# Will this change to a Trainium2 kernel pass its check?

The kernel runs 3 model parts in a row (persimmon, moonl, qwen317) on the 8 cores of one Trainium2 chip. It is written with Tile and Bass and kept as a source tree under src/, which a build step joins into one file. The check builds it, runs it in the instruction-level simulator with the race detector on, and compares the outputs with a reference. The source before the change passes.

## The change

~~~diff
--- a/src/common/exchange.py
+++ b/src/common/exchange.py
@@ -1,6 +1,4 @@
 from contextlib import contextmanager
-from concourse import mybir
-from concourse.replica_groups import get_cc_xor_peer_info
 CORES = 8
 ALL = [list(range(CORES))]
 class Exchange:
@@ -20,21 +18,6 @@
         self.send(dst, src, rearrange="R (S i) n -> S (R i) n")
     def gather(self, dst, src):
         self.send(dst, src, repeat="R p k i -> S p R k i")
-    def gather_rows(self, dst, src):
-        self.send(dst, src, repeat="R p n -> S R p n")
     def stack_rows(self, dst, src):
         self.send(dst, src, repeat="R p n -> S (R p) n")
-    def to_first(self, dst, src):
-        sem = self.call.sems[self.used]
-        self.used += 1
-        for arm in self.job.tc.SwitchCoreId([mybir.EngineType.Pool], n=128):
-            rank = arm.logical % CORES
-            first = arm.logical - rank
-            if rank:
-                peer = get_cc_xor_peer_info(arm.logical, rank)
-                to = dict(pid=peer.peer_pid, routing_id=peer.peer_routing_id, dma_engine_mask=peer.peer_dma_mask)
-                self.call.remote_dma(dst(rank), src, remote_sem=sem, **to)
-            else:
-                masks = [get_cc_xor_peer_info(first + r, r).peer_dma_mask for r in range(1, CORES)]
-                self.call.wait_inc(sem, sum(m.bit_count() for m in masks), acquire=[dst(r) for r in range(1, CORES)])
 
--- a/src/common/tables.py
+++ b/src/common/tables.py
@@ -29,7 +29,7 @@
 def vectors(job, names):
     m, at, first = job.mem, 0, {}
     job.touch(m.vec_rows)
-    batch = Batch(job, job.sp, "vectors_landed")
+    batch = Batch(job, job.act, "vectors_landed")
     for name in names:
         src = job.ins[name]
         n = src.shape[0] // P
--- a/src/moonl/plan.py
+++ b/src/moonl/plan.py
@@ -50,6 +50,10 @@
     put("qt", (128, 384), F32, 135424, (7, 7))
     put("qx", (128, 384), F32, 136960, (7, 7))
     put("qraw", (128, 384), BF16, 138496, (7, 7))
+    put("yrows0", (48, 1536), BF16, 103424, (10, 11))
+    put("yrows1", (32, 1536), BF16, 177152, (10, 11))
+    for t in range(5):
+        put(f"leaf{t}", (128, 1536), BF16, 90112 + 3072 * (t - 3) if t > 2 else 139264 + 3072 * t, (10, 11) if t > 2 else (11, 11))
     for i in range(2):
         put(f"turn2_{i}", (128, 5, 128), F32, 124160 + 2560 * i, (7, 7))
         put(f"silu{i}", (128, 384), F32, 134144 + 1536 * i, (9, 9))
--- a/src/moonl/tail.py
+++ b/src/moonl/tail.py
@@ -1,15 +1,15 @@
 from src.common.fold import fold
 from src.common.order import hold
-from src.moonl.config import HALVES, TILES, WIDTH, rows
+from src.moonl.config import HALVES, WIDTH, rows
 def rows_out(job, half, banks):
     m, n = job.mem, rows(half)
-    out, res = getattr(m, f"rows{half}"), getattr(m, f"res2{half}")
+    out, res = getattr(m, f"yrows{half}"), getattr(m, f"res2{half}")
     received = [getattr(m, f"recv{t}")[:, :WIDTH] for t in HALVES[half]]
     job.touch(res)
     marks, read = fold(job, received, n, WIDTH, banks, res[:], out[:n, :])
     job.result([out, *(getattr(m, f"recv{t}") for t in HALVES[half])], [*marks, read])
-def store(job, half, source):
-    out = job.outs[1].rearrange("(t r i) d -> r t i d", t=TILES, r=8)
-    for j, t in enumerate(HALVES[half]):
-        job.sp.dma_start(out[:, t], source[:, 16 * j : 16 * j + 16, :])
+def store(job, t):
+    leaf, at = getattr(job.mem, f"leaf{t}"), 16 * (t % 3)
+    job.exchange.stack_rows(leaf[:], getattr(job.mem, f"yrows{t // 3}")[at : at + 16, :])
+    job.sp.dma_start(job.outs[1][128 * t : 128 * t + 128, :], leaf[:])
 
--- a/src/persimmon/opening.py
+++ b/src/persimmon/opening.py
@@ -20,8 +20,6 @@
         plan.load_rows(job, self.rows)
         job.act.preload_act_table_set("natural_log_exp_and_others")
         norms.constants(job)
-        plan.load_weights(job)
-        plan.load_bias_rows(job)
         job.v_marks, job.qkT_marks = [None] * 6, [None] * 6
         self.rotation, self.sets, self.full, self.flipped = Rotation(job), {}, {}, {}
     def norm(self, half):
@@ -31,11 +29,15 @@
             norm_in.columns(job)
         job.pe_ready = job.tables_ready
         norm_in.flip_half(job, half, normed, m.banks[4:6] if half else m.banks[6:8])
-    def spread(self):
+    def spread(self, vectors):
+        tables.vectors(self.job, vectors)
         spread_rows(self.job, self.rows.landed(), self.mem.banks[2:4])
         turn_tables(self.job)
     def arrange(self, half):
         marks = norm_in.arrange(self.job, half)
+        if half:
+            plan.load_weights(self.job, marks[-2:])
+            plan.load_bias_rows(self.job)
         self.flipped.update(dict.fromkeys(range(3 * half, 3 * half + 3), marks))
     def banks(self, t):
         return (self.mem.banks[7], self.mem.banks[6]) if t == 5 else (self.mem.banks[t % 3], self.mem.banks[3 + t % 3])
@@ -58,8 +60,7 @@
                 self.finish(t - 1)
             if t > 1:
                 self.flip(t - 2, 6 + t % 2)
-    def close(self, vectors, bank):
-        tables.vectors(self.job, vectors)
+    def close(self, bank):
         tables.columns(self.job, self.mem.banks[bank])
         self.job.result([self.mem.hT], [self.sets[5].flipped])
 
--- a/src/persimmon/plan.py
+++ b/src/persimmon/plan.py
@@ -54,6 +54,8 @@
     put("flipped1", (128, 16, 48), BF16, 195072, (0, 4))
     put("rows0", (48, 2048), BF16, 196608, (0, 11))
     put("rows1", (48, 2048), BF16, 200704, (0, 11))
+    for t in range(6):
+        put(f"page{t}", (128, 2048), BF16, 4096 * t, (10, 11))
     put("table16", (128, 560), BF16, 204800, (0, 11))
     put("vec_cols", (128, 128), F32, 205920, (0, 11))
     put("bias_rows", (33, 2048), BF16, 206432, (0, 7))
@@ -81,11 +83,11 @@
         at += src.shape[1]
     for j, n in enumerate(("cos", "sin")):
         batch.load(m.angles[:, j], ins[f"persimmon_{n}"].rearrange("(t p) c -> p t c", p=128))
-def load_weights(job):
+def load_weights(job, after):
     m, ins, load = job.mem, job.ins, job.stream.load
     job.touch(m.wo, m.wup, m.wdn)
     wo = ins["persimmon_w_o"].rearrange("(k p) c -> p k c", p=128)
-    job.wo_marks = [load(m.wo[:, k, :], wo[:, k, :]) for k in range(2)]
+    job.wo_marks = [load(m.wo[:, k, :], wo[:, k, :], after) for k in range(2)]
     wup = ins["persimmon_w_up"].rearrange("(k p) c -> p k c", p=128)
     job.wup_marks = [load(m.wup[:, 4 * k : 4 * k + 4, :], wup[:, 4 * k : 4 * k + 4, :]) for k in range(4)]
     wdn = ins["persimmon_w_down"].rearrange("(k p) c -> p k c", p=128)
--- a/src/persimmon/tail.py
+++ b/src/persimmon/tail.py
@@ -1,6 +1,6 @@
 from src.common.fold import fold
 from src.common.order import hold
-from src.persimmon.config import HALVES, TILES, WIDTH
+from src.persimmon.config import HALVES, WIDTH
 ROWS = 48
 def rows_out(job, half, banks):
     m = job.mem
@@ -12,8 +12,8 @@
     marks, read = fold(job, received, ROWS, WIDTH, banks, res, rows, bias)
     job.result([rows, *received], [*marks, read])
     return marks
-def store(job, half, source):
-    out = job.outs[0].rearrange("(t r i) d -> r t i d", t=TILES, r=8)
-    for j, t in enumerate(HALVES[half]):
-        job.sp.dma_start(out[:, t], source[:, 16 * j : 16 * j + 16, :])
+def store(job, t):
+    page, rows = getattr(job.mem, f"page{t}"), getattr(job.mem, f"rows{t // 3}")
+    job.exchange.stack_rows(page[:], rows[16 * (t % 3) : 16 * (t % 3) + 16, :])
+    job.sp.dma_start(job.outs[0][128 * t : 128 * t + 128, :], page[:])
 
--- a/src/qwen317/plan.py
+++ b/src/qwen317/plan.py
@@ -19,21 +19,21 @@
     put("angles3", (32, 2, 64), BF16, 206944, (8, 11))
     put("turn3", (32, 2, 2, 128), F32, 207200, (8, 11))
     put("pick", (32, 2), F32, 209248, (8, 11))
-    put("x3", (16, 2048), F32, 0, (11, 11))
-    put("h3", (16, 2048), BF16, 8192, (11, 11))
-    put("h3T", (128, 16, 32), BF16, 23424, (11, 11))
-    put("qk3", (32, 2, 128), F32, 12800, (11, 11))
-    put("v3", (32, 128), F32, 13824, (11, 11))
-    put("turned3", (32, 2, 128), F32, 14336, (11, 11))
-    put("crossed3", (32, 2, 128), F32, 15360, (11, 11))
-    put("junk3", (32, 128), F32, 16384, (11, 11))
-    put("qkr3", (32, 2, 128), BF16, 16896, (11, 11))
-    put("stats3", (32, 16), F32, 17408, (11, 11))
-    put("p3", (32, 512), BF16, 17472, (11, 11))
-    put("mix3", (32, 128), F32, 18496, (11, 11))
-    put("mixr3", (32, 128), BF16, 19008, (11, 11))
-    put("mixT3", (128, 32), BF16, 19264, (11, 11))
-    put("y3", (16, 2048), BF16, 19328, (11, 11))
+    put("x3", (16, 2048), BF16, 173056, (11, 11))
+    put("h3", (16, 2048), BF16, 122880, (11, 11))
+    put("y3", (16, 2048), BF16, 126976, (11, 11))
+    put("h3T", (128, 16, 32), BF16, 131072, (11, 11))
+    put("qk3", (32, 2, 128), F32, 132096, (11, 11))
+    put("v3", (32, 128), F32, 133120, (11, 11))
+    put("turned3", (32, 2, 128), F32, 133632, (11, 11))
+    put("crossed3", (32, 2, 128), F32, 134656, (11, 11))
+    put("junk3", (32, 128), F32, 135680, (11, 11))
+    put("qkr3", (32, 2, 128), BF16, 136192, (11, 11))
+    put("stats3", (32, 16), F32, 136704, (11, 11))
+    put("p3", (32, 512), BF16, 136768, (11, 11))
+    put("mix3", (32, 128), F32, 137792, (11, 11))
+    put("mixr3", (32, 128), BF16, 138304, (11, 11))
+    put("mixT3", (128, 32), BF16, 138560, (11, 11))
 def load_keys(job, parts, after):
     m = job.mem
     job.touch(m.kcache)
--- a/src/schedule.py
+++ b/src/schedule.py
@@ -1,4 +1,3 @@
-from src.common.arena import BF16
 from src.common.attend import advance, finish
 from src.common.warm import keep
 from src.moonl import attention as m_attention
@@ -36,7 +35,7 @@
             opening.norm(1)
         x.gather(m.first1[:], m.flipped1[:])
         with job.section():
-            opening.spread()
+            opening.spread(p_plan.VECTORS + m_plan.VECTORS + q_plan.VECTORS)
             opening.projections()
             steps = p_attention.begin(job).tiles(range(6), sender(job))
             advance(steps, 2)
@@ -51,7 +50,7 @@
             opening.finish(5)
             advance(steps, 1)
             opening.flip(5, 7)
-            opening.close(p_plan.VECTORS + m_plan.VECTORS + q_plan.VECTORS, 7)
+            opening.close(7)
     return opening.own, steps
 def persimmon_attention_up(job, own, steps):
     m, x = job.mem, job.exchange
@@ -147,15 +146,10 @@
             full = projection.keys_values(1)
             q_plan.load_keys(job, (2, 3), [asked])
     return attention, steps, full
-def send_y0(job, buffer, half):
-    rows = getattr(job.mem, f"rows{half}")
-    job.exchange.to_first(lambda r: buffer[r], rows[:])
-    job.sp.dma_start(buffer[0], rows[:])
 def moonl_attention(job, attention, steps, projected):
     m, x = job.mem, job.exchange
     received = numbered(m, "recv", range(5))
     narrow = lambda t: t[:, : m_config.WIDTH]
-    y0 = job.y0
     if True:
         for t in range(5):
             with job.section():
@@ -179,8 +173,6 @@
         with job.section():
             own, _ = m_enter.flip(job, 1, m.middle_normed, normed, "moonl_g_m", (m.banks[4], m.banks[5]))
         x.gather(m.tokens1[:], own[:])
-        for half in range(2):
-            send_y0(job, y0[half], half)
         job.act.preload_act_table_set("silu_and_others")
         for half in range(2):
             with job.section():
@@ -193,7 +185,7 @@
                 else:
                     q_plan.load_weights(job, [projected])
                     q_plan.load_small(job, [projected])
-    return gate_up, y0
+    return gate_up
 def moonl_down_qwen317(job, gate_up):
     m, x = job.mem, job.exchange
     received = numbered(m, "recv", range(6))
@@ -206,20 +198,21 @@
                 copies, _ = m_mlp.down(job, t, rows, banks, gate_up.ready)
                 job.result([rows], copies)
             x.scatter(narrow(received[t]), narrow(rows))
-    def send_y1(half):
-        x.to_first(lambda r: job.y1[half][r], own_rows(job, half))
-        job.sp.dma_start(job.y1[half][0], own_rows(job, half))
     down(4, 3, 0)
     with job.section():
         m_tail.rows_out(job, 1, m.ring(6, 7))
-    x.stack_rows(narrow(received[5]), m.rows1[16:32, : m_config.WIDTH])
+    x.stack_rows(narrow(received[5]), m.yrows1[16:32, :])
     down(1, 2)
-    send_y1(1)
+    for t in range(6):
+        p_tail.store(job, t)
+    for t in (3, 4):
+        m_tail.store(job, t)
     with job.section():
         normed = q_enter.pick(job, m.recv5, q_banks)
     with job.section():
         m_tail.rows_out(job, 0, m.ring(6, 7))
-    send_y1(0)
+    for t in range(3):
+        m_tail.store(job, t)
     with job.section():
         keep(job, m.banks[5], 4)
         q_enter.flip(job, normed, flip_bank)
@@ -236,21 +229,13 @@
     m_plan.place(job.mem)
     q_plan.place(job.mem)
     m = job.mem
-    job.y0 = [job.nc.dram_tensor(f"y0_rows{half}", [8, 48, 2048], BF16) for half in range(2)]
-    job.y1 = [job.nc.dram_tensor(f"y1_rows{half}", [8, m_config.rows(half), m_config.WIDTH], BF16) for half in range(2)]
     gathers = [m.gathered0, m.gathered1, m.tokens0, m.tokens1, m.latent0, m.latent1]
-    buffers = [*(t[:] for t in numbered(m, "recv", range(6)) + gathers), *(y[:, :, :] for y in job.y0 + job.y1)]
+    pages = numbered(m, "page", range(6)) + numbered(m, "leaf", range(5))
     with job.tc.manual_schedule():
-      own, steps = persimmon_opening(job)
-      with job.exchange.block(buffers, sends=36):
-        persimmon_attention_up(job, own, steps)
-        gate_up, y0 = moonl_attention(job, *persimmon_down_moonl_entry(job))
-        with job.tc.If(job.rank < 1):
-            for half in range(2):
-                p_tail.store(job, half, y0[half])
-        moonl_down_qwen317(job, gate_up)
-        with job.tc.If(job.rank < 1):
-            for half in range(2):
-                m_tail.store(job, half, job.y1[half])
-            job.sp.dma_start(job.outs[2][:, :], job.mem.y3[:])
+        own, steps = persimmon_opening(job)
+        with job.exchange.block([t[:] for t in numbered(m, "recv", range(6)) + gathers + pages], sends=43):
+            persimmon_attention_up(job, own, steps)
+            gate_up = moonl_attention(job, *persimmon_down_moonl_entry(job))
+            moonl_down_qwen317(job, gate_up)
+        job.sp.dma_start(job.outs[2][:, :], m.y3[:])
 
~~~

## Review

The change moves tiles in the plans, replaces to_first with stack_rows and alters load order. In what order do the stages of the unchanged kernel run, and where do the sends stand?

~~~text
$ cat -n src/schedule.py | sed -n '1,80p'
1	from src.common.arena import BF16
2	from src.common.attend import advance, finish
3	from src.common.warm import keep
4	from src.moonl import attention as m_attention
5	from src.moonl import config as m_config
6	from src.moonl import enter as m_enter
7	from src.moonl import middle as m_middle
8	from src.moonl import mlp as m_mlp
9	from src.moonl import plan as m_plan
10	from src.moonl import project as m_project
11	from src.moonl import tail as m_tail
12	from src.persimmon import attention as p_attention
13	from src.persimmon import middle as p_middle
14	from src.persimmon import mlp as p_mlp
15	from src.persimmon import opening as p_opening
16	from src.persimmon import plan as p_plan
17	from src.persimmon import tail as p_tail
18	from src.qwen317 import attend as q_attend
19	from src.qwen317 import enter as q_enter
20	from src.qwen317 import finish as q_finish
21	from src.qwen317 import plan as q_plan
22	from src.qwen317 import prepare as q_prepare
23	from src.qwen317 import project as q_project
24	def numbered(m, name, numbers):
25	    return [getattr(m, f"{name}{i}") for i in numbers]
26	def sender(job):
27	    return lambda tile: getattr(job.mem, f"send{tile % 3}")
28	def persimmon_opening(job):
29	    m, x = job.mem, job.exchange
30	    with x.block([m.first0[:], m.first1[:]], sends=2):
31	        with job.section():
32	            opening = p_opening.Opening(job)
33	            opening.norm(0)
34	        x.gather(m.first0[:], m.flipped0[:])
35	        with job.section():
36	            opening.norm(1)
37	        x.gather(m.first1[:], m.flipped1[:])
38	        with job.section():
39	            opening.spread()
40	            opening.projections()
41	            steps = p_attention.begin(job).tiles(range(6), sender(job))
42	            advance(steps, 2)
43	            opening.all(5)
44	            m_plan.load_projections(job, [opening.full[5]])
45	            opening.finish(4)
46	            opening.flip(3, 5)
47	            opening.begin(5)
48	            advance(steps, 2)
49	            opening.flip(4, 7)
50	            advance(steps, 1)
51	            opening.finish(5)
52	            advance(steps, 1)
53	            opening.flip(5, 7)
54	            opening.close(p_plan.VECTORS + m_plan.VECTORS + q_plan.VECTORS, 7)
55	    return opening.own, steps
56	def persimmon_attention_up(job, own, steps):
57	    m, x = job.mem, job.exchange
58	    received = numbered(m, "recv", range(6))
59	    if True:
60	        for t in range(6):
61	            if t == 4:
62	                with job.section():
63	                    advance(steps, 1)
64	                    normed = p_middle.norm_rows(job, 0, own[0], m.ring(0, 1, 7))
65	                    advance(steps, 2)
66	                    p_middle.flip_half(job, 0, normed, (m.banks[0], m.banks[1]))
67	                x.gather(m.gathered0[:], m.flipped0[:])
68	            with job.section():
69	                _, rows, copies = finish(steps)
70	                job.result([rows], copies)
71	            x.scatter(received[t][:], rows[:])
72	        assert next(steps, None) is None
73	        up = p_mlp.Up(job)
74	        with job.section():
75	            up.blocks(0, range(0, 1))
76	            normed = p_middle.norm_rows(job, 1, own[1], m.ring(6, 7))
77	            up.blocks(0, range(1, 4))
78	            p_middle.flip_half(job, 1, normed, (m.banks[4], m.banks[5]))
79	        x.gather(m.gathered1[:], m.flipped1[:])
80	        with job.section():
~~~

What order do the later stages in lines 81 to 160 have, and which banks and tiles do they name?

~~~text
$ cat -n src/schedule.py | sed -n '81,160p'
81	            up.blocks(0, range(4, 8))
82	        with job.section():
83	            raised = up.blocks(1, range(8))
84	            m_plan.load_gate_up(job, [raised])
85	            m_plan.load_attention(job, [raised])
86	    job.up_ready = up.ready
87	def own_rows(job, half):
88	    return getattr(job.mem, f"rows{half}")[: m_config.rows(half), : m_config.WIDTH]
89	def enter_moonl(job, half):
90	    m = job.mem
91	    job.tail_marks[half] = p_tail.rows_out(job, half, m.ring(6, 7))[-1:]
92	    return m_enter.norm(job, half, own_rows(job, half), job.tail_marks[half], m.entry_normed)
93	def persimmon_down_moonl_entry(job):
94	    m, x = job.mem, job.exchange
95	    received = numbered(m, "recv", range(6))
96	    gathers = [m.tokens0, m.tokens1, m.latent0, m.latent1]
97	    job.tail_marks, job.normed2_read, job.latn_read = [None, None], None, None
98	    flips = (m.banks[4], m.banks[5])
99	    if True:
100	        banks = m.ring(0, 1, 2, 3)
101	        for t in range(6):
102	            rows = sender(job)(t)
103	            with job.section():
104	                if t == 3:
105	                    m_project.widen_angles(job)
106	                    m_attention.silence_copy(job)
107	                if t == 4:
108	                    normed = enter_moonl(job, 0)
109	                copies, lowered = p_mlp.down(job, t, rows, banks, (job.up_ready, *job.wdn_marks))
110	                job.result([rows], copies)
111	            x.scatter(received[t][:], rows[:])
112	            if t == 4:
113	                with job.section():
114	                    own, flipped = m_enter.flip(job, 0, m.entry_normed, normed, "moonl_g_a", flips)
115	                x.gather(m.tokens0[:], own[:])
116	        projection = m_project.Projection(job)
117	        with job.section():
118	            ready = m_enter.latent(job, 0, own, flipped, m.banks[6])
119	            job.wdn2_marks, job.kcache_marks = [None] * 2, [None] * 4
120	            m_plan.load_down(job, 0, [lowered])
121	            m_project.turn_tables(job, m.banks[4], [lowered])
122	            lat = m_enter.flip_latent(job, 0, ready, m.banks[7])
123	        x.gather(m.latent0[:], lat[:])
124	        with job.section():
125	            asked = projection.queries(0)
126	            job.result([m.tokens0], [asked])
127	            m_plan.load_down(job, 1, [asked])
128	            projection.arrange(0)
129	            normed = enter_moonl(job, 1)
130	        with job.section():
131	            q_plan.load_keys(job, (0, 1), [projection.keys_values(0)])
132	            own, flipped = m_enter.flip(job, 1, m.entry_normed, normed, "moonl_g_a", flips)
133	        x.gather(m.tokens1[:], own[:])
134	        attention = m_attention.begin(job, projection.marks)
135	        steps = attention.tiles(range(5), sender(job))
136	        with job.section():
137	            ready = m_enter.latent(job, 1, own, flipped, m.banks[6])
138	            advance(steps, 4)
139	            lat = m_enter.flip_latent(job, 1, ready, m.banks[7])
140	        x.gather(m.latent1[:], lat[:])
141	        with job.section():
142	            advance(steps, 2)
143	            projection.banks, projection.swap_banks = m.ring(0, 1, 7), m.ring(4)
144	            asked = projection.queries(1)
145	            job.result([m.tokens1], [asked])
146	            projection.arrange(1)
147	            full = projection.keys_values(1)
148	            q_plan.load_keys(job, (2, 3), [asked])
149	    return attention, steps, full
150	def send_y0(job, buffer, half):
151	    rows = getattr(job.mem, f"rows{half}")
152	    job.exchange.to_first(lambda r: buffer[r], rows[:])
153	    job.sp.dma_start(buffer[0], rows[:])
154	def moonl_attention(job, attention, steps, projected):
155	    m, x = job.mem, job.exchange
156	    received = numbered(m, "recv", range(5))
157	    narrow = lambda t: t[:, : m_config.WIDTH]
158	    y0 = job.y0
159	    if True:
160	        for t in range(5):
~~~

Lines 87-92 showed persimmon rows0 and rows1 written through p_tail.rows_out and own_rows giving their slices; lines 150-153 showed the old sends. What do lines 161 to 239 order after them, and where do pick and recv5 stand?

~~~text
$ cat -n src/schedule.py | sed -n '160,239p'
160	        for t in range(5):
161	            with job.section():
162	                _, rows, copies = finish(steps)
163	                job.result([rows], copies)
164	            x.scatter(narrow(received[t]), narrow(rows))
165	            if t == 3:
166	                with job.section():
167	                    normed = m_middle.norm_rows(job, 0, m.ring(0, 1))
168	        assert next(steps, None) is None
169	        with job.section():
170	            q_prepare.clear(job, [attention.read])
171	            job.key_marks = [None] * 8
172	            q_prepare.flip_keys(job, range(8), m.ring(2, 3))
173	            own, _ = m_enter.flip(job, 0, m.middle_normed, normed, "moonl_g_m", (m.banks[4], m.banks[5]))
174	        x.gather(m.tokens0[:], own[:])
175	        with job.section():
176	            normed = m_middle.norm_rows(job, 1, m.ring(0, 1))
177	            q_prepare.flip_keys(job, range(8, 16), m.ring(2, 3))
178	        gate_up = m_mlp.GateUp(job)
179	        with job.section():
180	            own, _ = m_enter.flip(job, 1, m.middle_normed, normed, "moonl_g_m", (m.banks[4], m.banks[5]))
181	        x.gather(m.tokens1[:], own[:])
182	        for half in range(2):
183	            send_y0(job, y0[half], half)
184	        job.act.preload_act_table_set("silu_and_others")
185	        for half in range(2):
186	            with job.section():
187	                full = gate_up.blocks(half, range(m_config.HIDDEN_BLOCKS))
188	                job.result([getattr(m, f"tokens{half}")], [full])
189	                if half:
190	                    q_plan.load_values(job, [full])
191	                    q_prepare.tables(job)
192	                    job.act.preload_act_table_set("natural_log_exp_and_others")
193	                else:
194	                    q_plan.load_weights(job, [projected])
195	                    q_plan.load_small(job, [projected])
196	    return gate_up, y0
197	def moonl_down_qwen317(job, gate_up):
198	    m, x = job.mem, job.exchange
199	    received = numbered(m, "recv", range(6))
200	    narrow = lambda t: t[:, : m_config.WIDTH]
201	    banks, q_banks, flip_bank = m.ring(0, 1, 2, 3), m.ring(0, 1, 2, 3), m.banks[4]
202	    def down(*tiles):
203	        for t in tiles:
204	            rows = sender(job)(t)
205	            with job.section():
206	                copies, _ = m_mlp.down(job, t, rows, banks, gate_up.ready)
207	                job.result([rows], copies)
208	            x.scatter(narrow(received[t]), narrow(rows))
209	    def send_y1(half):
210	        x.to_first(lambda r: job.y1[half][r], own_rows(job, half))
211	        job.sp.dma_start(job.y1[half][0], own_rows(job, half))
212	    down(4, 3, 0)
213	    with job.section():
214	        m_tail.rows_out(job, 1, m.ring(6, 7))
215	    x.stack_rows(narrow(received[5]), m.rows1[16:32, : m_config.WIDTH])
216	    down(1, 2)
217	    send_y1(1)
218	    with job.section():
219	        normed = q_enter.pick(job, m.recv5, q_banks)
220	    with job.section():
221	        m_tail.rows_out(job, 0, m.ring(6, 7))
222	    send_y1(0)
223	    with job.section():
224	        keep(job, m.banks[5], 4)
225	        q_enter.flip(job, normed, flip_bank)
226	        q_project.project(job, m.banks[5])
227	        scored = q_attend.scores(job, m.banks[6], flip_bank)
228	        softened = q_attend.soften(job, m.banks[6], scored)
229	        mixed = q_attend.values(job, m.banks[7], flip_bank, softened)
230	        q_finish.product(job, mixed, q_banks, m.y3)
231	    x.stack_rows(m.recv4[:], m.y3[:])
232	    with job.section():
233	        q_finish.total(job, m.recv4, q_banks)
234	def run(job):
235	    p_plan.place(job.mem)
236	    m_plan.place(job.mem)
237	    q_plan.place(job.mem)
238	    m = job.mem
239	    job.y0 = [job.nc.dram_tensor(f"y0_rows{half}", [8, 48, 2048], BF16) for half in range(2)]
~~~

Lines 212-233 showed pick after the send of recv5 and total after the send into recv4; in the diff the stores of page0-5, leaf3 and leaf4 stand between down(1, 2) and pick, those of leaf0-2 after rows_out(0). Which offsets and stage spans do persimmon tiles hold, for page0-5 at bytes 0 to 24576?

~~~text
$ cat -n src/persimmon/plan.py | sed -n '1,80p'
1	import concourse.bass as bass
2	from src.common import attend
3	from src.common.arena import BF16, F32
4	EIGHT = ("core_a", "core_b", "hbm")
5	SHARDS = {
6	    **{f"persimmon_w_{n}": (None, EIGHT) for n in ("q", "k", "v", "up")},
7	    **{f"persimmon_b_{n}": (EIGHT,) for n in ("q", "k", "v", "up")},
8	    **{f"persimmon_w_{n}": (EIGHT, None) for n in ("o", "down")},
9	}
10	VECTORS = [f"persimmon_{n}" for n in ("g_m", "b_m", "b_up")]
11	def place(mem):
12	    put = mem.place
13	    put("first0", (128, 8, 16, 48), BF16, 0, (0, 0))
14	    put("first1", (128, 8, 16, 48), BF16, 12288, (0, 0))
15	    put("gathered0", (128, 8, 16, 48), BF16, 0, (1, 4))
16	    put("gathered1", (128, 8, 16, 48), BF16, 12288, (1, 4))
17	    put("hT", (128, 16, 768), BF16, 24576, (0, 0))
18	    for i in range(6):
19	        put(f"recv{i}", (128, 2048), BF16, 24576 + 4096 * i, (1, 11))
20	    put("wqkv", (128, 3, 16, 256), BF16, 49152, (0, 0))
21	    put("wup", (128, 16, 1024), BF16, 73728, (0, 4))
22	    put("wdn", (128, 8, 2048), BF16, 106496, (0, 6))
23	    put("wo", (128, 2, 2048), BF16, 139264, (0, 2))
24	    put("qkT", (128, 4, 768), BF16, 147456, (1, 2))
25	    put("v", (128, 6, 256), BF16, 153600, (0, 2))
26	    put("hidT", (128, 8, 6, 128), BF16, 139264, (3, 6))
27	    for i in range(2):
28	        put(f"qk{i}", (128, 8, 64), F32, 156672 + 2048 * i, (0, 0))
29	        put(f"turned{i}", (128, 8, 64), F32, 160768 + 2048 * i, (0, 0))
30	        put(f"squares{i}", (128, 8, 64), F32, 164864 + 2048 * i, (0, 0))
31	        put(f"crossed{i}", (128, 8, 32), F32, 168960 + 1024 * i, (0, 0))
32	        put(f"qkr{i}", (128, 512), BF16, 171008 + 1024 * i, (0, 0))
33	        put(f"qk_sums{i}", (128, 16), F32, 192256 + 64 * i, (0, 0))
34	    put("turn_a", (128, 6, 2, 64), F32, 186112, (0, 0))
35	    put("turn_b", (128, 6, 2, 32), F32, 189184, (0, 0))
36	    put("angles", (128, 2, 6, 16), BF16, 177792, (0, 0))
37	    put("head_gain", (128, 2, 64), F32, 183744, (0, 0))
38	    put("small_rows", (1, 896), BF16, 184256, (0, 0))
39	    put("norm_cols16", (128, 2, 16), BF16, 179968, (0, 0))
40	    put("norm_cols", (128, 2, 16), F32, 180032, (0, 0))
41	    put("qkv_bias", (128, 768), BF16, 190720, (0, 0))
42	    put("normed0", (48, 2048), BF16, 147456, (0, 0))
43	    put("normed1", (48, 2048), BF16, 173056, (0, 0))
44	    put("table32", (128, 560), F32, 181248, (0, 0))
45	    put("vec_rows", (128, 128), BF16, 183488, (0, 0))
46	    put("res0", (48, 2048), F32, 156672, (1, 5))
47	    put("res1", (48, 2048), F32, 164864, (1, 7))
48	    for i in range(2):
49	        put(f"relu{i}", (128, 384), F32, 151552 + 1536 * i, (3, 4))
50	    attend.place(mem, "p_", 173056, (1, 2))
51	    for i in range(3):
52	        put(f"send{i}", (128, 2048), BF16, 181248 + 4096 * i, (1, 11))
53	    put("flipped0", (128, 16, 48), BF16, 193536, (0, 4))
54	    put("flipped1", (128, 16, 48), BF16, 195072, (0, 4))
55	    put("rows0", (48, 2048), BF16, 196608, (0, 11))
56	    put("rows1", (48, 2048), BF16, 200704, (0, 11))
57	    put("table16", (128, 560), BF16, 204800, (0, 11))
58	    put("vec_cols", (128, 128), F32, 205920, (0, 11))
59	    put("bias_rows", (33, 2048), BF16, 206432, (0, 7))
60	    put("ones", (33, 128), BF16, 211776, (0, 7))
61	    put("room", (128, 32), F32, 210528, (0, 11))
62	    put("room2", (128, 32), F32, 210656, (0, 11))
63	    put("eps", (128, 2), F32, 210784, (0, 11))
64	def load_inputs(job):
65	    m, ins, load = job.mem, job.ins, job.stream.load
66	    job.touch(m.wqkv, m.norm_cols16)
67	    cols = ((j, ins[f"persimmon_{n}"].rearrange("(p k) -> p k", k=16)) for j, n in enumerate(("g_a", "b_a")))
68	    job.norm_cols_marks = [load(m.norm_cols16[:, j, :], src) for j, src in cols]
69	    job.wqkv_marks = [[], []]
70	    for part in range(2):
71	        for j, n in enumerate("qkv"):
72	            w = ins[f"persimmon_w_{n}"].rearrange("(p k) c -> p k c", k=16)
73	            ks = slice(8 * part, 8 * part + 8)
74	            job.wqkv_marks[part].append(load(m.wqkv[:, j, ks, :], w[:, ks, :]))
75	def load_rows(job, batch):
76	    m, ins, at = job.mem, job.ins, 0
77	    job.touch(m.small_rows, m.angles)
78	    for n in ("b_q", "b_k", "b_v", "g_qn", "g_kn"):
79	        src = ins[f"persimmon_{n}"].rearrange("(o c) -> o c", o=1)
80	        batch.load(m.small_rows[:, at : at + src.shape[1]], src)
~~~

Lines 13-19 put first0, first1, gathered0, gathered1 at bytes 0 to 24576 until stage 4, and recv0-5 at 24576 up; lines 55-56 hold rows0 and rows1 until stage 11. Which moonl tiles lie at bytes 0 to 24576 and near yrows0, yrows1 and leaf0-4 in stages 10 and 11?

~~~text
$ cat -n src/moonl/plan.py | sed -n '1,80p'
1	import concourse.bass as bass
2	import numpy as np
3	from src.common import attend
4	from src.common.arena import BF16, F32
5	EIGHT, FOUR = ("core_a", "core_b", "hbm"), ("core_a", "core_b")
6	SHARDS = {
7	    "moonl_w_q": (None, FOUR),
8	    "moonl_w_lift": (None, FOUR),
9	    "moonl_w_o": (FOUR, None),
10	    "moonl_w_gate": (None, EIGHT),
11	    "moonl_w_up": (None, EIGHT),
12	    "moonl_w_down": (EIGHT, None),
13	}
14	VECTORS = [f"moonl_{n}" for n in ("g_a", "g_c", "g_m")]
15	def place(mem):
16	    put = mem.place
17	    put("tokens0", (128, 8, 12, 48), BF16, 0, (5, 9))
18	    put("tokens1", (128, 8, 12, 32), BF16, 9216, (5, 9))
19	    put("latent0", (128, 8, 4, 48), BF16, 15360, (5, 7))
20	    put("latent1", (128, 8, 4, 32), BF16, 18432, (5, 7))
21	    put("v2", (128, 5, 256), BF16, 20480, (7, 8))
22	    put("krT", (128, 5, 128), BF16, 23040, (7, 8))
23	    put("wq2", (128, 12, 384), BF16, 49152, (1, 7))
24	    put("wkv", (128, 12, 448), BF16, 58368, (1, 7))
25	    put("wlift", (128, 3, 512), BF16, 69120, (1, 7))
26	    put("wgu", (128, 12, 1024), BF16, 73728, (5, 9))
27	    put("wo2", (128, 2, 1536), BF16, 98304, (5, 8))
28	    put("wdn2", (128, 4, 1536), BF16, 139264, (7, 10))
29	    put("qnT", (128, 2, 5, 128), BF16, 151552, (7, 8))
30	    put("knT", (128, 2, 5, 128), BF16, 154112, (7, 8))
31	    put("hid2T", (128, 4, 5, 128), BF16, 151552, (9, 10))
32	    put("res20", (48, 1536), F32, 156672, (8, 11))
33	    put("res21", (32, 1536), F32, 164864, (8, 11))
34	    attend.place(mem, "m_", 173056, (8, 8))
35	    put("own0", (128, 12, 48), BF16, 193536, (5, 10))
36	    put("ownlat0", (128, 4, 48), BF16, 194688, (5, 10))
37	    put("own1", (128, 12, 32), BF16, 195072, (5, 10))
38	    put("ownlat1", (128, 4, 32), BF16, 195840, (5, 10))
39	    put("entry_normed", (48, 1536), BF16, 156672, (6, 7))
40	    put("middle_normed", (48, 1536), BF16, 130048, (8, 10))
41	    put("lat32", (48, 128), F32, 104448, (5, 7))
42	    put("latn", (48, 512), BF16, 104960, (5, 7))
43	    put("room3", (128, 8), F32, 210816, (5, 11))
44	    put("own_angles", (48, 2, 2, 32), BF16, 210848, (1, 7))
45	    put("angles2", (128, 2, 5, 32), BF16, 211104, (1, 7))
46	    put("odd_flag", (128, 1), F32, 211744, (0, 8))
47	    put("qrT", (128, 5, 128), BF16, 122880, (7, 8))
48	    put("wide_angles", (128, 2, 5, 128), BF16, 176896, (5, 7))
49	    put("latp", (128, 3, 5, 128), BF16, 173056, (7, 7))
50	    put("qt", (128, 384), F32, 135424, (7, 7))
51	    put("qx", (128, 384), F32, 136960, (7, 7))
52	    put("qraw", (128, 384), BF16, 138496, (7, 7))
53	    for i in range(2):
54	        put(f"turn2_{i}", (128, 5, 128), F32, 124160 + 2560 * i, (7, 7))
55	        put(f"silu{i}", (128, 384), F32, 134144 + 1536 * i, (9, 9))
56	def load_projections(job, after):
57	    m, ins, load = job.mem, job.ins, job.stream.load
58	    job.touch(m.wq2, m.wkv, m.wlift, m.angles2, m.own_angles, m.odd_flag)
59	    odd = job.rank % 2
60	    by_block = lambda name: ins[f"moonl_{name}"].rearrange("(k p) c -> p k c", p=128)
61	    job.wkv_mark = load(m.wkv[:], by_block("w_kv"), after)
62	    job.wq2_marks = []
63	    for h in range(2):
64	        for first, width, at in ((0, 128, 128 * h), (128, 64, 256 + 64 * h)):
65	            src = by_block("w_q")[:, :, bass.ds(odd * 192 + (192 * h + first), width)]
66	            job.wq2_marks.append(load(m.wq2[:, :, at : at + width], src, after))
67	    job.wlift_mark = load(m.wlift[:], by_block("w_lift")[:, :, bass.ds(odd * 256, 512)], after)
68	    job.angle2_marks = []
69	    for j, n in enumerate(("cos", "sin")):
70	        src = ins[f"moonl_{n}"]
71	        job.angle2_marks.append(load(m.angles2[:, j], src.rearrange("(t p) c -> p t c", p=128)))
72	        for t in range(5):
73	            half, at = t // 3, 16 * (t % 3)
74	            own = src[bass.ds(job.rank * 16 + 128 * t, 16), :]
75	            job.angle2_marks.append(load(m.own_angles[at : at + 16, half, j, :], own))
76	    flags = job.nc.inline_tensor(np.repeat(np.array([[1.0], [0.0]], np.float32), 128, axis=1), name="odd_flags")
77	    job.flag_mark = load(m.odd_flag[:], flags[bass.ds(odd, 1), :].rearrange("o p -> p o"))
78	def load_attention(job, after):
79	    m, odd = job.mem, job.rank % 2
80	    job.touch(m.wo2)
~~~

Lines 17-28 put tokens0/1, latent0/1, v2 and krT under page0-5, wgu under leaf3/4 until stage 9, and wdn2 under leaf0-2 until stage 10. How does the exchange acquire destinations and count sends?

~~~text
$ cat -n src/common/exchange.py | sed -n '1,39p'
1	from contextlib import contextmanager
2	from concourse import mybir
3	from concourse.replica_groups import get_cc_xor_peer_info
4	CORES = 8
5	ALL = [list(range(CORES))]
6	class Exchange:
7	    def __init__(self, job):
8	        self.job, self.call, self.used = job, None, 0
9	    @contextmanager
10	    def block(self, buffers, sends):
11	        with self.job.tc.collective(replica_groups=ALL, sems=sends, shared_outs=buffers) as self.call:
12	            self.used = 0
13	            yield
14	    def send(self, dst, src, **pattern):
15	        sem = self.call.sems[self.used]
16	        self.used += 1
17	        count = self.call.remote_dma_broadcast_einops(dst, src, remote_sem=sem, **pattern)
18	        self.call.wait_inc(sem, count, acquire=[dst])
19	    def scatter(self, dst, src):
20	        self.send(dst, src, rearrange="R (S i) n -> S (R i) n")
21	    def gather(self, dst, src):
22	        self.send(dst, src, repeat="R p k i -> S p R k i")
23	    def gather_rows(self, dst, src):
24	        self.send(dst, src, repeat="R p n -> S R p n")
25	    def stack_rows(self, dst, src):
26	        self.send(dst, src, repeat="R p n -> S (R p) n")
27	    def to_first(self, dst, src):
28	        sem = self.call.sems[self.used]
29	        self.used += 1
30	        for arm in self.job.tc.SwitchCoreId([mybir.EngineType.Pool], n=128):
31	            rank = arm.logical % CORES
32	            first = arm.logical - rank
33	            if rank:
34	                peer = get_cc_xor_peer_info(arm.logical, rank)
35	                to = dict(pid=peer.peer_pid, routing_id=peer.peer_routing_id, dma_engine_mask=peer.peer_dma_mask)
36	                self.call.remote_dma(dst(rank), src, remote_sem=sem, **to)
37	            else:
38	                masks = [get_cc_xor_peer_info(first + r, r).peer_dma_mask for r in range(1, CORES)]
39	                self.call.wait_inc(sem, sum(m.bit_count() for m in masks), acquire=[dst(r) for r in range(1, CORES)])
~~~

Exchange lines 10-18 pass the block's buffers as shared_outs to tc.collective and name dst in the acquire= of wait_inc. How does Job turn result, touch and section into orders or waits, and what do the queues act, sp and stream mean?

~~~text
$ cat -n src/common/job.py | sed -n '1,34p'
1	from contextlib import contextmanager
2	from src.common.arena import Arena
3	from src.common.exchange import Exchange
4	from src.common.order import Clock, hold
5	from src.common.stream import Stream
6	class Job:
7	    def __init__(self, tc, ins, outs):
8	        self.tc, self.nc, self.ins, self.outs = tc, tc.nc, ins, outs
9	        nc = tc.nc
10	        self.pe, self.dve, self.act, self.pool, self.sp = nc.tensor, nc.vector, nc.scalar, nc.gpsimd, nc.sync
11	        self.P, self.V, self.A, self.G = (Clock(tc, f"{n}_count") for n in ("pe", "dve", "act", "pool"))
12	        self.mem = Arena(nc)
13	        self.early, self.late = tc.alloc_semaphore("section_open"), tc.alloc_semaphore("section_result")
14	        self.stream = Stream(self, depth=12)
15	        self.exchange = Exchange(self)
16	        self.rank, self.rank_on_act = self.sp.partition_id(), self.act.partition_id()
17	        self.done, self.results = None, []
18	    @contextmanager
19	    def section(self):
20	        self.done, self.results = {(self.early, 1): [], (self.late, 1): []}, []
21	        with self.tc.tile_critical(done=self.done):
22	            self.pe.nop().then_inc(self.early, 1)
23	            yield
24	            hold(self.pool, *self.results)
25	            self.pool.nop().then_inc(self.late, 1)
26	        self.done = None
27	    def touch(self, *tensors):
28	        listed = self.done[self.early, 1]
29	        for t in tensors:
30	            if all(t.name != x.name for x in listed):
31	                listed.append(t[:])
32	    def result(self, tensors, marks):
33	        self.done[self.late, 1] += [t[:] for t in tensors]
34	        self.results += marks
~~~

Job lines 18-34 list touched and result tensors under two section semaphores. The change moves the loads of the weights and the vectors and puts vectors on act; the other half of the load order lies in the stream. How do Stream.load and Batch count, and on which engine do they wait?

~~~text
$ cat -n src/common/stream.py | sed -n '1,21p'
1	from src.common.order import Mark, hold
2	class Stream:
3	    def __init__(self, job, depth):
4	        self.job, self.depth, self.count = job, depth, 0
5	        self.sems = [job.tc.alloc_semaphore(f"load{i}") for i in range(depth)]
6	    def load(self, dst, src, after=()):
7	        sp, lap, sem = self.job.sp, self.count // self.depth, self.sems[self.count % self.depth]
8	        if lap:
9	            sp.wait_ge(sem, 16 * lap)
10	        hold(sp, *after)
11	        sp.dma_start(dst, src).then_inc(sem, 16)
12	        self.count += 1
13	        return Mark(sem, 16 * lap + 16)
14	class Batch:
15	    def __init__(self, job, engine, name):
16	        self.engine, self.sem, self.count = engine, job.tc.alloc_semaphore(name), 0
17	    def load(self, dst, src):
18	        self.engine.dma_start(dst, src).then_inc(self.sem, 16)
19	        self.count += 1
20	    def landed(self):
21	        return Mark(self.sem, 16 * self.count)
~~~

stream.py showed SP waiting for a lap and marks. Which qwen317 tiles hold 103424 to 106496, 122880 to 138624 and 173056 to 180224, and until when?

~~~text
$ cat -n src/qwen317/plan.py | sed -n '1,67p'
1	import numpy as np
2	from src.common.arena import BF16, F32
3	EIGHT = ("core_a", "core_b", "hbm")
4	SHARDS = {
5	    **{f"qwen317_w_{n}": (None, EIGHT) for n in "qkv"},
6	    **{f"qwen317_{n}_past": (None, EIGHT, None, None) for n in "kv"},
7	    "qwen317_w_o": (EIGHT, None),
8	}
9	VECTORS = ["qwen317_g_a"]
10	def place(mem):
11	    put = mem.place
12	    put("kcache", (128, 16, 512), BF16, 106496, (7, 11))
13	    put("wqkv3", (128, 16, 512), BF16, 57344, (8, 11))
14	    put("wo3", (128, 2, 2048), BF16, 49152, (8, 11))
15	    put("vcache", (128, 16, 4, 128), BF16, 73728, (10, 11))
16	    put("spread_q", (128, 16, 32), BF16, 98304, (9, 11))
17	    put("spread_p", (128, 4, 16, 32), BF16, 99328, (9, 11))
18	    put("gain3", (32, 2, 128), BF16, 206432, (8, 11))
19	    put("angles3", (32, 2, 64), BF16, 206944, (8, 11))
20	    put("turn3", (32, 2, 2, 128), F32, 207200, (8, 11))
21	    put("pick", (32, 2), F32, 209248, (8, 11))
22	    put("x3", (16, 2048), F32, 0, (11, 11))
23	    put("h3", (16, 2048), BF16, 8192, (11, 11))
24	    put("h3T", (128, 16, 32), BF16, 23424, (11, 11))
25	    put("qk3", (32, 2, 128), F32, 12800, (11, 11))
26	    put("v3", (32, 128), F32, 13824, (11, 11))
27	    put("turned3", (32, 2, 128), F32, 14336, (11, 11))
28	    put("crossed3", (32, 2, 128), F32, 15360, (11, 11))
29	    put("junk3", (32, 128), F32, 16384, (11, 11))
30	    put("qkr3", (32, 2, 128), BF16, 16896, (11, 11))
31	    put("stats3", (32, 16), F32, 17408, (11, 11))
32	    put("p3", (32, 512), BF16, 17472, (11, 11))
33	    put("mix3", (32, 128), F32, 18496, (11, 11))
34	    put("mixr3", (32, 128), BF16, 19008, (11, 11))
35	    put("mixT3", (128, 32), BF16, 19264, (11, 11))
36	    put("y3", (16, 2048), BF16, 19328, (11, 11))
37	def load_keys(job, parts, after):
38	    m = job.mem
39	    job.touch(m.kcache)
40	    src = job.ins["qwen317_k_past"].rearrange("b o (p j) e -> p (b o) (j e)", j=4)
41	    for i in parts:
42	        job.kcache_marks[i] = job.stream.load(m.kcache[:, 4 * i : 4 * i + 4, :], src[:, 4 * i : 4 * i + 4], after)
43	def load_values(job, after):
44	    m = job.mem
45	    job.touch(m.vcache)
46	    src = job.ins["qwen317_v_past"].rearrange("b o (p j) e -> p (b o) j e", j=4)
47	    job.vcache_marks = [job.stream.load(m.vcache[:, 4 * i : 4 * i + 4], src[:, 4 * i : 4 * i + 4], after) for i in range(4)]
48	def load_weights(job, after):
49	    m, load = job.mem, job.stream.load
50	    job.touch(m.wqkv3, m.wo3)
51	    job.wqkv3_marks = []
52	    for n, at, width in (("q", 0, 256), ("k", 256, 128), ("v", 384, 128)):
53	        w = job.ins[f"qwen317_w_{n}"].rearrange("(k p) c -> p k c", p=128)
54	        job.wqkv3_marks.append(load(m.wqkv3[:, :, at : at + width], w, after))
55	    wo = job.ins["qwen317_w_o"].rearrange("(k p) c -> p k c", p=128)
56	    job.wo3_mark = load(m.wo3[:], wo, after)
57	def load_small(job, after):
58	    m, ins, load = job.mem, job.ins, job.stream.load
59	    job.touch(m.gain3, m.angles3, m.pick)
60	    job.small3_marks = []
61	    for j, n in enumerate(("g_qn", "g_kn")):
62	        g = ins[f"qwen317_{n}"].rearrange("(o c) -> o c", o=1).broadcast_to([32, 128])
63	        job.small3_marks.append(load(m.gain3[:, j, :], g, after))
64	    for j, n in enumerate(("cos", "sin")):
65	        job.small3_marks.append(load(m.angles3[:, j, :], ins[f"qwen317_{n}"].broadcast_to([32, 64]), after))
66	    pick = job.nc.inline_tensor((np.arange(32)[:, None] % 2 == np.arange(2)[None, :]).astype(np.float32), name="pick")
67	    job.small3_marks.append(load(m.pick[:], pick[:, :], after))
~~~

The qwen plan placed vcache up to 90112, spread_p up to 103424 and kcache from 106496 to 122880, so the new q and yrows tiles meet none of these. The load order depends on arrange. Which marks does norm_in.arrange return, so that marks[-2:] in the change hold SP on which engine clocks?

~~~text
$ cat -n src/persimmon/norm_in.py | sed -n '1,44p'
1	from concourse import mybir
2	from src.common.flip import flip_rows
3	from src.common.norms import layer_stats
4	from src.common.order import hold
5	from src.persimmon.config import BLOCKS, EPS
6	Op, Act = mybir.AluOpType, mybir.ActivationFunctionType
7	ROWS = 48
8	ON_ACT = (2, 5, 8, 11, 14)
9	def columns(job):
10	    m = job.mem
11	    job.touch(m.norm_cols16, m.norm_cols)
12	    hold(job.dve, *job.norm_cols_marks)
13	    job.norm_cols_ready = job.V.tick(job.dve.tensor_copy(m.norm_cols[:], m.norm_cols16[:]))
14	def norm_half(job, half, arrived):
15	    m, dve = job.mem, job.dve
16	    x, out = getattr(m, f"rows{half}"), getattr(m, f"normed{half}")
17	    job.touch(x, out, m.room)
18	    hold(dve, *arrived)
19	    parts = [x[:, 512 * i : 512 * i + 512] for i in range(4)]
20	    mean, scale, ready = layer_stats(job, parts, EPS, m.room[:ROWS, :])
21	    hold(dve, ready)
22	    return job.V.tick(dve.tensor_scalar(out[:], x[:], mean, scale, Op.subtract, Op.mult))
23	def flip_half(job, half, normed, banks):
24	    m = job.mem
25	    src, out = getattr(m, f"normed{half}"), getattr(m, f"flipped{half}")
26	    job.touch(src, m.norm_cols)
27	    hold(job.dve, job.norm_cols_ready)
28	    hold(job.act, job.norm_cols_ready)
29	    block = lambda k: src[:].rearrange("p (c k) -> p k c", k=BLOCKS)[:, k, :]
30	    gain, bias = (lambda k: m.norm_cols[:, 0, k : k + 1]), (lambda k: m.norm_cols[:, 1, k : k + 1])
31	    marks, _ = flip_rows(job, block, ROWS, BLOCKS, banks, out, gain, bias, (normed,))
32	    job.result([out], marks)
33	def arrange(job, half):
34	    m, marks = job.mem, []
35	    src = getattr(m, f"first{half}")
36	    for k in range(BLOCKS):
37	        dst = m.hT[:, k, 384 * half : 384 * half + 384].rearrange("p (t r i) -> p r t i", t=3, r=8)
38	        part = src[:, :, k, :].rearrange("p r (t i) -> p r t i", i=16)
39	        if k in ON_ACT:
40	            marks.append(job.A.tick(job.act.activation(dst, part, Act.Copy)))
41	        else:
42	            marks.append(job.V.tick(job.dve.tensor_copy(dst, part)))
43	    job.result([src], [marks[-1], marks[-2]])
44	    return marks
~~~

norm_in.py showed marks[-2:] on the act and dve clocks. Does bias_rows have readers before arrange(1), and which lines of src/ use the marks of wo and bias and the rows tiles by getattr?

~~~text
$ grep -rnE 'wo_marks|bias_[a-z_]*mark|bias_ready|m\.ones|m\.bias_rows|f"rows|\bsend\b|rows\[:\]|gate_up\.ready|self\.ready' src
src/moonl/tail.py:6:    out, res = getattr(m, f"rows{half}"), getattr(m, f"res2{half}")
src/moonl/mlp.py:34:        self.ready = slot.free
src/moonl/middle.py:7:    x, res = getattr(m, f"rows{half}"), getattr(m, f"res2{half}")
src/schedule.py:27:    return lambda tile: getattr(job.mem, f"send{tile % 3}")
src/schedule.py:71:            x.scatter(received[t][:], rows[:])
src/schedule.py:88:    return getattr(job.mem, f"rows{half}")[: m_config.rows(half), : m_config.WIDTH]
src/schedule.py:111:            x.scatter(received[t][:], rows[:])
src/schedule.py:151:    rows = getattr(job.mem, f"rows{half}")
src/schedule.py:152:    job.exchange.to_first(lambda r: buffer[r], rows[:])
src/schedule.py:153:    job.sp.dma_start(buffer[0], rows[:])
src/schedule.py:206:                copies, _ = m_mlp.down(job, t, rows, banks, gate_up.ready)
src/common/exchange.py:14:    def send(self, dst, src, **pattern):
src/common/exchange.py:20:        self.send(dst, src, rearrange="R (S i) n -> S (R i) n")
src/common/exchange.py:22:        self.send(dst, src, repeat="R p k i -> S p R k i")
src/common/exchange.py:24:        self.send(dst, src, repeat="R p n -> S R p n")
src/common/exchange.py:26:        self.send(dst, src, repeat="R p n -> S (R p) n")
src/common/attend.py:35:    def tiles(self, tiles, send):
src/common/attend.py:50:                self.collect(units[i - 1], send(units[i - 1].tile))
src/persimmon/norm_in.py:16:    x, out = getattr(m, f"rows{half}"), getattr(m, f"normed{half}")
src/persimmon/tail.py:7:    rows, res = getattr(m, f"rows{half}"), getattr(m, f"res{half}")
src/persimmon/tail.py:9:    job.touch(res, m.ones, m.bias_rows)
src/persimmon/tail.py:10:    hold(job.pe, job.bias_row_marks[1], job.ones_ready)
src/persimmon/tail.py:11:    bias = m.ones[32:33, :], m.bias_rows[32:33, :]
src/persimmon/mlp.py:33:        self.ready = slot.free
src/persimmon/plan.py:52:        put(f"send{i}", (128, 2048), BF16, 181248 + 4096 * i, (1, 11))
src/persimmon/plan.py:88:    job.wo_marks = [load(m.wo[:, k, :], wo[:, k, :]) for k in range(2)]
src/persimmon/plan.py:94:    rows, first = getattr(job.mem, f"rows{half}"), job.rank if batch.engine is job.sp else job.rank_on_act
src/persimmon/plan.py:98:    job.touch(job.mem.bias_rows)
src/persimmon/plan.py:99:    job.bias_row_marks = []
src/persimmon/plan.py:102:        job.bias_row_marks.append(job.stream.load(job.mem.bias_rows[row : row + 1, :], b))
src/persimmon/attention.py:9:        self.out_marks = job.wo_marks
src/persimmon/middle.py:12:    rows, res = getattr(m, f"rows{half}"), getattr(m, f"res{half}")
src/persimmon/middle.py:14:    job.touch(res, rows, m.room2, m.ones, m.bias_rows)
src/persimmon/middle.py:15:    hold(job.pe, job.bias_row_marks[0], job.ones_ready)
src/persimmon/middle.py:17:    bias = m.ones[0:1, :], m.bias_rows[0:1, :]
src/persimmon/middle.py:24:    return job.V.tick(dve.tensor_scalar(rows[:], res[:], mean, scale, Op.subtract, Op.mult))
src/persimmon/middle.py:27:    rows, out = getattr(m, f"rows{half}"), getattr(m, f"flipped{half}")
src/persimmon/rotate.py:10:    job.touch(m.ones, m.small_rows, m.qkv_bias, m.head_gain, *(b.pair for b in banks))
src/persimmon/rotate.py:11:    job.ones_ready = job.V.tick(job.dve.memset(m.ones[:], 1.0))
src/persimmon/rotate.py:13:    pe.matmul(banks[0].f32, m.ones[:1, :], m.small_rows[:, :512], start=True, stop=True)
(42 lines in all)
~~~

The listing answered the marks: attention.py line 9 takes the marks of wo, and middle.py and tail.py use the bias rows, after the moved loads. Do copies in moonl down follow its reads of wdn2, and gate_up.ready its reads of tokens and wgu?

~~~text
$ cat -n src/moonl/mlp.py | sed -n '1,41p'
1	from concourse import mybir
2	from src.common.order import Ring, Slot, hold
3	from src.common.products import partial_sums
4	from src.moonl.config import BLOCKS, HALVES, HIDDEN_BLOCKS, WIDTH
5	Op, Act = mybir.AluOpType, mybir.ActivationFunctionType
6	class GateUp:
7	    def __init__(self, job):
8	        m = job.mem
9	        self.job, self.banks = job, m.ring(0, 1, 2, 3)
10	        self.silus = Ring([Slot(m.silu0), Slot(m.silu1)])
11	    def blocks(self, half, which):
12	        job, m, pe, act, dve = self.job, self.job.mem, self.job.pe, self.job.act, self.job.dve
13	        tokens, tiles = getattr(m, f"tokens{half}"), HALVES[half]
14	        width = 128 * len(tiles)
15	        job.touch(m.wgu, m.hid2T)
16	        hold(pe, *job.wgu_marks)
17	        for h in which:
18	            slot, fulls, banks = self.silus.next(), [], [self.banks.next() for _ in range(2)]
19	            for j, bank in enumerate(banks):
20	                job.touch(bank.pair, slot.t)
21	                hold(pe, bank.free)
22	                for k in range(BLOCKS):
23	                    w = m.wgu[:, k, 512 * j + 128 * h : 512 * j + 128 * h + 128]
24	                    last = pe.matmul(bank.f32[:, :width], w, tokens[:, :, k, :], start=k == 0, stop=k == BLOCKS - 1)
25	                fulls.append(job.P.tick(last))
26	            hold(act, fulls[0], slot.free)
27	            banks[0].free = job.A.tick(act.activation(slot.t[:, :width], banks[0].f32[:, :width], Act.Silu))
28	            hold(dve, fulls[1], banks[0].free)
29	            order = dict(r=8, t=len(tiles))
30	            out = m.hid2T[:, h, tiles[0] : tiles[-1] + 1, :].rearrange("p t (r i) -> p r t i", r=8)
31	            gate = slot.t[:, :width].rearrange("p (r t i) -> p r t i", **order)
32	            up = banks[1].f32[:, :width].rearrange("p (r t i) -> p r t i", **order)
33	            banks[1].free = slot.free = job.V.tick(dve.tensor_tensor(out, gate, up, Op.mult))
34	        self.ready = slot.free
35	        return fulls[1]
36	def down(job, tile, out, banks, wait):
37	    m = job.mem
38	    job.touch(m.hid2T, m.wdn2)
39	    rows = lambda k: m.hid2T[:, k, tile, :]
40	    weights = lambda k, cut: m.wdn2[:, k, cut]
41	    return partial_sums(job, banks, rows, HIDDEN_BLOCKS, weights, WIDTH, out, (wait, *job.wdn2_marks))
~~~

The last lines show moonl down reading wdn2 and handing its waits to partial_sums, whose body was not read, and gate_up.ready coming after the matmuls on wgu and tokens. Still open are the bound on 43 semaphores, whether outs is per core, the Tile entry order for leaf over wo and wup, and whether send0 is written before columns reads vec_rows. Does the changed kernel pass with these open?

## Verdict

1. Buffers to core 0 become broadcasts into page0-5 and leaf0-4. Sends number 8 + 10 + 7 + 18 = 43, each with its own slot; no bound was read.
2. Placement: vcache 73728+16384 ends at 90112, where leaf3 starts; spread_p ends at 103424, where yrows0 starts and runs to 106496, kcache's start; kcache ends at 122880 = h3; x3 ends at 177152 = yrows1. None meet.
3. Weighs most: a peer may still read what a page or leaf overwrites. The section of rows_out(1) ends with Pool holding marks (job.py 24) that need recv3 and recv4 from the peers, so their gate_up matmuls on wgu and tokens, ahead of down, are over. leaf0-2 lie over wdn2 but follow rows_out(0), which needs recv0-2, sent after down(0), (1), (2). That copies follow the matmuls is likely; partial_sums was not read.
4. yrows keeps the persimmon rows from being overwritten before their sends.
5. load_weights makes SP hold an act and a dve mark of arrange(1), issued before; wo and bias_rows are read later. vectors on act uses one total; send0 overlaps vec_rows, open.
6. outs written by eight cores and entry order stay open, and are weighed lower. Likely outcome: passes.

Forecast: passes.

## The check

~~~text
tile_stack_persimmon_moonl_qwen317.py: 39 modules, 1798 lines
Relative error of output 0 in the simulator: 3.856e-03
Relative error of output 1 in the simulator: 5.331e-03
Relative error of output 2 in the simulator: 5.075e-03
1 passed
~~~

## What the pass rests on

The check passed with errors of 3.856e-03, 5.331e-03 and 5.075e-03 for outputs 0 to 2. The page sends follow down(1, 2), behind the section of rows_out(1). How do these lines stand in the changed schedule, so that this order alone can be taken away?

~~~text
$ cat -n src/schedule.py | sed -n '170,228p'
170	            normed = m_middle.norm_rows(job, 1, m.ring(0, 1))
171	            q_prepare.flip_keys(job, range(8, 16), m.ring(2, 3))
172	        gate_up = m_mlp.GateUp(job)
173	        with job.section():
174	            own, _ = m_enter.flip(job, 1, m.middle_normed, normed, "moonl_g_m", (m.banks[4], m.banks[5]))
175	        x.gather(m.tokens1[:], own[:])
176	        job.act.preload_act_table_set("silu_and_others")
177	        for half in range(2):
178	            with job.section():
179	                full = gate_up.blocks(half, range(m_config.HIDDEN_BLOCKS))
180	                job.result([getattr(m, f"tokens{half}")], [full])
181	                if half:
182	                    q_plan.load_values(job, [full])
183	                    q_prepare.tables(job)
184	                    job.act.preload_act_table_set("natural_log_exp_and_others")
185	                else:
186	                    q_plan.load_weights(job, [projected])
187	                    q_plan.load_small(job, [projected])
188	    return gate_up
189	def moonl_down_qwen317(job, gate_up):
190	    m, x = job.mem, job.exchange
191	    received = numbered(m, "recv", range(6))
192	    narrow = lambda t: t[:, : m_config.WIDTH]
193	    banks, q_banks, flip_bank = m.ring(0, 1, 2, 3), m.ring(0, 1, 2, 3), m.banks[4]
194	    def down(*tiles):
195	        for t in tiles:
196	            rows = sender(job)(t)
197	            with job.section():
198	                copies, _ = m_mlp.down(job, t, rows, banks, gate_up.ready)
199	                job.result([rows], copies)
200	            x.scatter(narrow(received[t]), narrow(rows))
201	    down(4, 3, 0)
202	    with job.section():
203	        m_tail.rows_out(job, 1, m.ring(6, 7))
204	    x.stack_rows(narrow(received[5]), m.yrows1[16:32, :])
205	    down(1, 2)
206	    for t in range(6):
207	        p_tail.store(job, t)
208	    for t in (3, 4):
209	        m_tail.store(job, t)
210	    with job.section():
211	        normed = q_enter.pick(job, m.recv5, q_banks)
212	    with job.section():
213	        m_tail.rows_out(job, 0, m.ring(6, 7))
214	    for t in range(3):
215	        m_tail.store(job, t)
216	    with job.section():
217	        keep(job, m.banks[5], 4)
218	        q_enter.flip(job, normed, flip_bank)
219	        q_project.project(job, m.banks[5])
220	        scored = q_attend.scores(job, m.banks[6], flip_bank)
221	        softened = q_attend.soften(job, m.banks[6], scored)
222	        mixed = q_attend.values(job, m.banks[7], flip_bank, softened)
223	        q_finish.product(job, mixed, q_banks, m.y3)
224	    x.stack_rows(m.recv4[:], m.y3[:])
225	    with job.section():
226	        q_finish.total(job, m.recv4, q_banks)
227	def run(job):
228	    p_plan.place(job.mem)
~~~

Which lines of the simulator source name the race detector's errors?

~~~text
$ grep -rnE 'RaceCondition|SemaphoreRace|vector.?clock|race_detect' lib/concourse/bass_interp.py
(library or docs, not printed)
~~~

Lines 201-207 showed the page sends behind the section of rows_out(1). page0-5 cover the bytes of tokens0 and tokens1. Does the check fail when the page sends stand ahead of down(4, 3, 0), with tiles, counts and sources unchanged?

The place of p_tail.store behind the section of rows_out(1) guards the bytes of tokens0 and tokens1 on the peers. That section makes Pool wait for sums of recv3 and recv4, which peers send after their gate_up matmuls. Ahead of down(4, 3, 0), Pool has waited for the last gate_up matmul of its own core, and nothing received since the tokens1 gather says that a peer has finished reading. The broadcast into page0-5 can then meet a matmul of a peer that still reads tokens1, so the race detector should report unordered accesses.

~~~diff
--- a/src/schedule.py
+++ b/src/schedule.py
@@ -198,13 +198,13 @@
                 copies, _ = m_mlp.down(job, t, rows, banks, gate_up.ready)
                 job.result([rows], copies)
             x.scatter(narrow(received[t]), narrow(rows))
+    for t in range(6):
+        p_tail.store(job, t)
     down(4, 3, 0)
     with job.section():
         m_tail.rows_out(job, 1, m.ring(6, 7))
     x.stack_rows(narrow(received[5]), m.yrows1[16:32, :])
     down(1, 2)
-    for t in range(6):
-        p_tail.store(job, t)
     for t in (3, 4):
         m_tail.store(job, t)
     with job.section():
~~~

The build should succeed and the run should fail with a RaceCondition between a remote write into a page tile and a tensor engine read of tokens0 or tokens1 on another core.

~~~text
tile_stack_persimmon_moonl_qwen317.py: 39 modules, 1798 lines
E   concourse.bass_interp.WorkerRaceCondition: Worker process crashed during simulation: 1 (exit code 1), 2 (exit code 1), 3 (exit code 1), 4 (exit code 1), 5 (exit code 1), 6 (exit code 1), 7 (exit code 1), 8 (exit code 1)
E   Worker 1 raised bass_rust.RaceCondition: Multi-core race on timed_kernel/page0_158: prior op issued by core 0, current op issued by core 6 (detected on core 0)
E   WRITE(timed_kernel/page0_158) without proper synchronization with prior op READ(timed_kernel/tokens0_171) which is core 0 PE instruction #1568, but this WRITE is only synchronized with core 0 PE instructions through #1483.
E   Prior Instruction I-4728 :  PE Matmult wait:S[dve_count]>=307 out=[dt.float32@pair1_set+512:[[1024, 128], [1, 384]]] in=[dt.bfloat16@timed_kernel/tokens0_171_set:[[4608, 128], [576, 8], [1, 48]], dt.bfloat16@timed_kernel/wgu_180_set+896:[[12288, 128], [1, 128]]] start_tensor_calc=True stop_tensor_calc=False tile_size=(128, 128) tile_position=(0, 0)  layer=timed_kernel
E   Current Instruction I-4954 :  PL RemoteDMABroadcastHostgenTriggerAnt wait:S[DMAHOSTGEN1_88]>=112 out=[dt.bfloat16@timed_kernel/page0_158_set:[[2048, 128], [1, 2048]]] in=[dt.bfloat16@timed_kernel/rows0_156_set:[[2048, 16], [1, 2048]]] contiguous_bytes=4096 remote_sem=151 remote_sem_name=collective_27_88 local_sem_update=SyncUpdate(sync_type='semaphore', id=168, ant_name='DMAHOSTGEN1_88', update_mode='sem-add-imm', update_value=16, update_reg=None) src_stride_d=0 src_stride_i=262144 src_stride_j=0 dst_stride_s=4194304 dst_stride_i=262144 dst_stride_j=0 dim_i=16 dim_j=1 dst_shared=False cce=0 cce_dtype=0 replica_group_size=8 port_peer_only=False  layer=timed_kernel
E   Prior READ AP: PhysicalAccessPattern(ap=[[4608, 128], [576, 8], [1, 48]], offset=0, dtype=dt.bfloat16, dynamic_ap_info=None, memref='timed_kernel/tokens0_171', memsetref='timed_kernel/tokens0_171_set', shape_register=None, bass_ap=None)
E   Current WRITE AP: PhysicalAccessPattern(ap=[[2048, 16], [1, 2048]], offset=196608, dtype=dt.bfloat16, dynamic_ap_info=None, memref='timed_kernel/page0_158', memsetref='timed_kernel/page0_158_set', shape_register=None, bass_ap=None)
E   Shadow view of prior READ:1297
E   Shadow view of current WRITE:1816
E   Prior Instruction Traceback:
E     File "test_sim_stack_persimmon_moonl_qwen317.py", line 1161, in test_tile_stack_persimmon_moonl_qwen317
E       _rtest()
E     File "test_sim_stack_persimmon_moonl_qwen317.py", line 867, in test_tile_stack_persimmon_moonl_qwen317
E       _ret = tile_stack_persimmon_moonl_qwen317_kernel(tc, ins, outs)
E     File "src/main.py:9, in tile_stack_persimmon_moonl_qwen317_kernel
E       schedule__run(common_job__Job(tc, ins, outs))
E     File "src/schedule.py:238, in schedule__run
E       gate_up = schedule__moonl_attention(job, *schedule__persimmon_down_moonl_entry(job))
E     File "src/schedule.py:179, in schedule__moonl_attention
E       full = gate_up.blocks(half, range(moonl_config__HIDDEN_BLOCKS))
E     File "src/moonl/mlp.py:24, in blocks
E       last = pe.matmul(bank.f32[:, :width], w, tokens[:, :, k, :], start=k == 0, stop=k == moonl_config__BLOCKS - 1)
E   Current Instruction Traceback:
E     File "test_sim_stack_persimmon_moonl_qwen317.py", line 1161, in test_tile_stack_persimmon_moonl_qwen317
E       _rtest()
E     File "test_sim_stack_persimmon_moonl_qwen317.py", line 867, in test_tile_stack_persimmon_moonl_qwen317
E       _ret = tile_stack_persimmon_moonl_qwen317_kernel(tc, ins, outs)
E     File "src/main.py:9, in tile_stack_persimmon_moonl_qwen317_kernel
E       schedule__run(common_job__Job(tc, ins, outs))
E     File "src/schedule.py:239, in schedule__run
E       schedule__moonl_down_qwen317(job, gate_up)
E     File "src/schedule.py:202, in schedule__moonl_down_qwen317
E       persimmon_tail__store(job, t)
E     File "src/persimmon/tail.py:17, in persimmon_tail__store
E       job.exchange.stack_rows(page[:], rows[16 * (t % 3) : 16 * (t % 3) + 16, :])
E     File "src/common/exchange.py:22, in stack_rows
E       self.send(dst, src, repeat="R p n -> S (R p) n")
E     File "src/common/exchange.py:15, in send
E       count = self.call.remote_dma_broadcast_einops(dst, src, remote_sem=sem, **pattern)
E     File "concourse/tile.py", line 989, in remote_dma_broadcast_einops
E     File "concourse/bass.py", line 830, in remote_dma_broadcast_einops
E   (The other workers' errors are in this exception's `raised`, and on stderr.)
1 failed
~~~

## Why

page0-3 share bytes with tokens0 and tokens1, which the matmuls of gate_up in src/moonl/mlp.py read on each core. In the changed src/schedule.py the page sends follow the rows_out(1) section, whose end makes Pool hold the fold's marks (src/common/job.py). That fold takes recv3 and recv4, which the cores fill by down, after gate_up. With the six stores moved ahead of down(4, 3, 0), the check raised a RaceCondition: core 6's write into page0 against core 0's matmul reading tokens0. The move also passed over the down sections and the recv5 send, so the run does not isolate the rows_out(1) wait; leaf0-4 were not tried. In these runs, a broadcast over bytes that peers' gate_up reads raced right after the sender's own gate_up, and held behind a fold of rows peers sent after theirs.

Read before the verdict: src/schedule.py:1-80, src/schedule.py:81-160, src/schedule.py:160-239, src/persimmon/plan.py:1-80, src/moonl/plan.py:1-80, src/common/exchange.py:1-39, src/common/job.py:1-34, src/common/stream.py:1-21, src/qwen317/plan.py:1-67, src/persimmon/norm_in.py:1-44, src/moonl/mlp.py:1-41.
